# Will this change to a Trainium2 kernel pass its check?

The kernel runs 3 model parts in a row (sdxl, openelm, qwen317) on the 8 cores of one Trainium2 chip. It is written with Tile and Bass and kept as a source tree under src/, which a build step joins into one file. The check builds it, runs it in the instruction-level simulator with the race detector on, and compares the outputs with a reference. The source before the change passes.

## The change

~~~diff
--- a/src/common/stream.py
+++ b/src/common/stream.py
@@ -6,8 +6,6 @@
 def in_columns(tensor, part, source, n=2):
     width = source.shape[-1] // n
     return [(tensor, part[..., width * i:width * i + width], source[..., width * i:width * i + width]) for i in range(n)]
-def by_row(tensor, part, source):
-    return [(tensor, part[:, :, j], source[:, :, j]) for j in range(source.shape[2])]
 class Stream:
     def __init__(self, k, loads):
         self.k, self.loads, self.i = k, loads, 0
--- a/src/openelm/ffn.py
+++ b/src/openelm/ffn.py
@@ -3,7 +3,7 @@
 from src.common.kernel import Act
 from src.common.matmul import gated, partial_sums
 from src.common.order import section
-from src.common.warm import paced, warm
+from src.common.warm import warm
 from src.openelm.config import KT, ROWS, SENT, TOKENS
 from src.qwen317 import rows as intake
 def up(s, banks):
@@ -36,8 +36,7 @@
     with section(k, "openelm_ffn") as s:
         s.act.eng.preload_act_table(Act.Silu)
         intake.start(s)
-        warm(s, 3, "e_ffn")
-        paced(s, 5, "e_ffn")
+        warm(s, 1, "e_ffn")
         s.dve.did(s.dve.eng.memset(t["e_hid"][64:128, len(ROWS) - 1, :], 0.0))
         banks = Banks(s, "e_ffn")
         ready = up(s, banks)
--- a/src/qwen317/config.py
+++ b/src/qwen317/config.py
@@ -1,5 +1,6 @@
 EPS = 1e-6
 KT = 16
+ORDER = [8 * a + 4 * g + j for a in range(2) for j in range(4) for g in range(2)]
 HALF = 384
 HIDDEN = 6
 
--- a/src/qwen317/ffn.py
+++ b/src/qwen317/ffn.py
@@ -6,18 +6,18 @@
 from src.common.order import section
 from src.common.outputs import store
 from src.common.warm import paced, warm
-from src.qwen317.config import HALF, HIDDEN, KT
+from src.qwen317.config import HALF, HIDDEN, ORDER
 def gains(s):
     t = s.k.t
     src = t["q_hR"][:].rearrange("p r (j q n) -> p j q r n", j=4, q=3)
-    out = []
-    for i in range(16):
+    out = {}
+    for n, i in enumerate(ORDER):
         q, j = i // 4, i % 4
         dst, g = t["q_hT"][:, i, :].rearrange("p (r n) -> p r n", r=8), vec(s.k, "qwen317_g_m", 4 * j + q)
-        if i % 2:
-            out.append((s.act, s.act.did(s.act.eng.activation(dst, src[:, j, q % 3], Act.Copy, scale=g))))
+        if n % 2:
+            out[i] = s.act, s.act.did(s.act.eng.activation(dst, src[:, j, q % 3], Act.Copy, scale=g))
         else:
-            out.append((s.dve, s.dve.did(s.dve.eng.tensor_scalar(out=dst, in0=src[:, j, q % 3], scalar1=g, scalar2=None, op0=Alu.mult))))
+            out[i] = s.dve, s.dve.did(s.dve.eng.tensor_scalar(out=dst, in0=src[:, j, q % 3], scalar1=g, scalar2=None, op0=Alu.mult))
     return out
 def up(s, ready):
     k, t, pe, dve = s.k, s.k.t, s.pe, s.dve
@@ -25,10 +25,10 @@
     banks = t.banks("q_ffn", "gated")
     def products(a):
         cols = slice(HALF * a, HALF * a + HALF)
-        for i in range(KT):
+        for i in ORDER:
             pe.wait(*ready[i])
             for ps, w in zip(banks[2 * a:2 * a + 2], ("q_wg", "q_wu")):
-                inst = pe.eng.matmul(ps[:, 0:HALF], t["q_hT"][:, i, :], t[f"{w}{i // 8}"][:, i % 8, cols], start=i == 0, stop=i == KT - 1)
+                inst = pe.eng.matmul(ps[:, 0:HALF], t["q_hT"][:, i, :], t[f"{w}{4 * (i // 8) + i % 4}"][:, i % 8 // 4, cols], start=i == ORDER[0], stop=i == ORDER[-1])
         counts.append(pe.did(inst))
     def hidden(a):
         cols = slice(HALF * a, HALF * a + HALF)
@@ -71,9 +71,9 @@
         s.seal(s.act, s.dve)
         warm(s, 5, "q_ffn")
         paced(s, 7, "q_ffn")
-        s.touch(t.bank("q_ffn", "spare"), "q_wg0", "q_wu0", "q_wg1")
+        s.touch(t.bank("q_ffn", "spare"), *(f"q_wg{i}" for i in range(8)), "q_wu0", "q_wu1")
         down(s, *up(s, gains(s)))
-        s.finished(s.pe, t["q_hT"], t["q_wg0"], t["q_wg1"], t["q_wu0"], t["q_wu1"], t["q_hn"], t["q_hid"], t["q_wdn0"], t["q_wdn1"], t["ident"])
+        s.finished(s.pe, t["q_hT"], *(t[f"q_w{n}{i}"] for n in "gu" for i in range(8)), t["q_hn"], t["q_hid"], t["q_wdn0"], t["q_wdn1"], t["ident"])
         others = k.pair[0], k.pair[2], k.pair[3]
         s.finished(s.act, t["q_hR"], t["q_hT"], t["vecs1"], t["q_sil"], t["epsc"], *others)
         s.finished(s.dve, t["q_hR"], t["q_hT"], t["vecs1"], t["q_sil"], t["q_hn"], t["q_hid"], *others)
--- a/src/qwen317/intake.py
+++ b/src/qwen317/intake.py
@@ -18,8 +18,7 @@
         v, m = rms_turn(s, ps, n, t["ste"], t.bank("q_intake", "small"), t.bank("q_intake", "turned"), EPS, "q_intake")
         out = t["q_hS"][:].rearrange("p (j q) n -> p j q n", j=4)
         dve.wait(pe, m)
-        for j in range(4):
-            n = dve.did(dve.eng.tensor_copy(out[:, j], v[:, j, 0:96].rearrange("p (q n) -> p q n", q=3)[:, :, 0:16]))
+        n = dve.did(dve.eng.tensor_copy(out, v[:, :, 0:96].rearrange("p j (q n) -> p j q n", q=3)[:, :, :, 0:16]))
         s.ready(dve, n, t["q_hS"])
         s.ready(s.act, ffn.total(s), t["y1"])
         dve.wait(pe)
--- a/src/qwen317/loads.py
+++ b/src/qwen317/loads.py
@@ -1,12 +1,12 @@
-from src.common.stream import by_row, in_columns, runs
+from src.common.stream import in_columns, runs
 def loads(k):
     t, ins = k.t, k.ins
     out = {}
-    for i in range(2):
-        for n in ("gate", "up"):
-            w, dst = runs(ins["qwen317_w_" + n], 4, 4), t[f"q_w{n[0]}{i}"]
-            for j, load in enumerate(by_row(dst, dst[:].rearrange("p (g j) n -> p g j n", j=4), w[:, 2 * i:2 * i + 2])):
-                out[f"q_{n}{4 * i + j}"] = [load]
+    for n in ("gate", "up"):
+        w = runs(ins["qwen317_w_" + n], 4, 4)
+        for i in range(8):
+            dst = t[f"q_w{n[0]}{i}"]
+            out[f"q_{n}{i}"] = [(dst, dst[:], w[:, 2 * (i // 4):2 * (i // 4) + 2, i % 4])]
     w = ins["qwen317_w_down"].rearrange("(a p b) n -> a p b n", a=2, b=3)
     for a in range(2):
         for i, load in enumerate(in_columns(t[f"q_wdn{a}"], t[f"q_wdn{a}"][:], w[a])):
--- a/src/qwen317/plan.py
+++ b/src/qwen317/plan.py
@@ -5,8 +5,8 @@
     "q_sum": [("sums", (2, 3), ()), ("spare", (4,), ())],
 }
 REGIONS = [
-    *((f"q_wg{i}", 12288 * i, [128, 8, 768], BF16, "s_rs", "q_ffn") for i in range(2)),
-    *((f"q_wu{i}", 24576 + 12288 * i, [128, 8, 768], BF16, "e_ag", "q_ffn") for i in range(2)),
+    *((f"q_wg{i}", 3072 * i, [128, 2, 768], BF16, "s_rs", "q_ffn") for i in range(8)),
+    *((f"q_wu{i}", 24576 + 3072 * i, [128, 2, 768], BF16, "e_ag", "q_ffn") for i in range(8)),
     *((f"q_wdn{a}", 105472 + 12288 * a, [128, 3, 2048], BF16, "e_rs", "q_ffn") for a in range(2)),
     ("pickQ", 211136, [128, 64], F32, "s_ffn", "q_sum"),
     ("q_hR", 147456, [128, 8, 192], BF16, "q_ag", "q_ffn"),
--- a/src/schedule.py
+++ b/src/schedule.py
@@ -32,12 +32,12 @@
             send_next()
             with section(k, "sums") as s:
                 consts.make_sums(s)
-        stream.go("gate0", sent=["opS0a", "opS0b", "opS0c", "opS1a", "opS1b", "ckvS"])
+        stream.go("gate0", "gate1", sent=["opS0a", "opS0b", "opS0c", "opS1a", "opS1b", "ckvS"])
         cross_kv.halves(k)
         with cross.exchange(k) as exchange:
             rows.first(k)
             exchange.rows()
-            stream.go("gate1", "up0", got=["h2Ra", "h2Rb"], behind=True)
+            stream.go("up0", got=["h2Ra", "h2Rb"], behind=True)
             cross.run(k)
             exchange.sums()
             stream.go("up1", sent=["coS0", "coS1"], got=["coR0", "coR1"])
@@ -47,19 +47,19 @@
             stream.go("down0", "down1", "e_qkv", "e_wo0", "e_wo1", "e_gate", sent=["h3Sa"])
             ffn.run(k)
             exchange.hidden_sums()
-            stream.go("e_wo2", "e_up", sent=["rsS0", "rsS1", "rsS2", "rsS3a", "rsS3b"])
+            stream.go("e_wo2", *q("gate", 0, 1), sent=["rsS0", "rsS1", "rsS2", "rsS3a", "rsS3b"])
             hand_over.run(k)
             exchange.keys()
-            stream.go("e_down", *q("gate", 0, 2), sent=["e_kvS"])
+            stream.go("e_up", "e_down", *q("gate", 1, 2), sent=["e_kvS"])
             e_attn.run(k)
             exchange.next_gather()
         with e_ffn.exchange(k):
-            stream.go(*q("gate", 2, 8), *q("up", 0, 2), sent=["e_hSa", "e_hSb"])
+            stream.go(*q("gate", 2, 8), *q("up", 0, 1), sent=["e_hSa", "e_hSb"])
             e_ffn.run(k)
-        stream.go(*q("up", 2, 6), sent=["e_rsS0", "e_rsS1a", "e_rsS1b"])
+        stream.go(*q("up", 1, 3), sent=["e_rsS0", "e_rsS1a", "e_rsS1b"])
         q_intake.run(k)
         q_ffn.gather(k)
-        stream.go(*q("up", 6, 8), *q("down", 0, 4), behind=True)
+        stream.go(*q("up", 3, 8), *q("down", 0, 4), behind=True)
         q_intake.store_out(k)
         q_ffn.run(k)
         q_ffn.exchange(k)
--- a/src/sdxl/attn.py
+++ b/src/sdxl/attn.py
@@ -106,14 +106,17 @@
         put = source.take()
         warm(s, 3, "attn", "idle", cut=2)
         heads.turn(8)
+        s.pe.wait(s.act, max(put, heads.exp[9]))
+        heads.project(0, (0,), (2,))
+        heads.project(1, (0,), (0, 1))
         heads.mix(1)
         heads.turn(9)
-        s.pe.wait(s.act, max(put, heads.exp[9]))
-        heads.project(0, (0,), (2,))
+        heads.project(0, (1,))
         heads.mix(2)
-        heads.project(0, (1,))
+        heads.project(1, (1,), (0, 1))
         heads.project(0, (2,))
-        heads.project(1, (0, 1, 2))
+        heads.project(1, (2,), (0, 1))
+        heads.project(1, (0, 1, 2), (2, 3))
         warm(s, 2, "attn", "idle", cut=2)
         s.finished(s.pe, "qT", "kTo", "kTr", "qT2", "kTo2", "kTr2", "vo", "vr", "P", "PT", "ident", "mixS", "s_wo", "memT", "s_wckv")
         s.seal(s.act, s.dve)
~~~

## Review

The first question is which files src/ holds, so that the placement, stream, and section code touched by the change can be found.

~~~text
$ wc -l src/*
     1 src/NAME
   206 src/build.py
    43 src/common/arena.py
    13 src/common/banks.py
   117 src/common/consts.py
    76 src/common/exchange.py
    64 src/common/fold.py
    18 src/common/kernel.py
    34 src/common/matmul.py
    63 src/common/order.py
    11 src/common/outputs.py
    11 src/common/peers.py
    32 src/common/quarter.py
    26 src/common/setup.py
    16 src/common/softmax.py
    35 src/common/stream.py
    17 src/common/warm.py
    14 src/main.py
    75 src/openelm/attn.py
     7 src/openelm/config.py
    62 src/openelm/ffn.py
    36 src/openelm/hand_over.py
    14 src/openelm/loads.py
    51 src/openelm/plan.py
    74 src/openelm/qkv.py
    32 src/openelm/rows.py
    30 src/openelm/tables.py
     4 src/qwen317/config.py
   109 src/qwen317/ffn.py
    36 src/qwen317/intake.py
    14 src/qwen317/loads.py
    21 src/qwen317/plan.py
    11 src/qwen317/rows.py
    66 src/schedule.py
   124 src/sdxl/attn.py
    11 src/sdxl/config.py
   151 src/sdxl/cross.py
    38 src/sdxl/cross_kv.py
    78 src/sdxl/ffn.py
    53 src/sdxl/ln1.py
    22 src/sdxl/loads.py
    71 src/sdxl/plan.py
    58 src/sdxl/qkv.py
    62 src/sdxl/rows.py
  2107 total
~~~

The listing gave src/common/order.py at 63 lines. How do section, touch, seal, ready and finished order accesses, and what does each wait on?

~~~text
$ cat -n src/common/order.py | sed -n '1,63p'
1	from contextlib import contextmanager
2	from concourse import mybir
3	class Lane:
4	    def __init__(self, name, eng, sem):
5	        self.name, self.eng, self.sem = name, eng, sem
6	        self.start()
7	    def start(self):
8	        self.n, self.seen = 0, {}
9	    def did(self, inst):
10	        inst.then_inc(self.sem, 1)
11	        self.n += 1
12	        return self.n
13	    def wait(self, lane, n=None):
14	        n = lane.n if n is None else n
15	        if self.seen.get(lane.name, 0) < n:
16	            self.eng.wait_ge(lane.sem, n)
17	            self.seen[lane.name] = n
18	    def copy(self, out, src, scale=None):
19	        if self.name == "act":
20	            return self.did(self.eng.copy(out, src) if scale is None else self.eng.activation(out, src, mybir.ActivationFunctionType.Copy, scale=scale))
21	        if scale is None:
22	            return self.did(self.eng.tensor_copy(out, src))
23	        return self.did(self.eng.tensor_scalar(out=out, in0=src, scalar1=scale, scalar2=None, op0=mybir.AluOpType.mult))
24	    def take(self, pe, n, out, src, scale=None):
25	        self.wait(pe, n)
26	        return self.copy(out, src, scale)
27	class Section:
28	    def __init__(self, k, done):
29	        self.k, self.done, self.last, self.sealed = k, done, [], []
30	        self.pe, self.act, self.dve, self.pool = (k.lanes[n] for n in ("pe", "act", "dve", "pool"))
31	        for lane in k.lanes.values():
32	            lane.start()
33	    def ready(self, lane, n, *tensors):
34	        self.done.setdefault((lane.sem, n), []).extend(t[:] for t in tensors)
35	    def finished(self, lane, *tensors):
36	        self.last.append((lane, [self.k.t[t] if isinstance(t, str) else t for t in tensors]))
37	    def early(self, lane, *parts):
38	        for part in parts:
39	            if lane.name == "act":
40	                lane.did(lane.eng.copy(part, self.k.t["epsc"][0:part.shape[0], 0:1]))
41	            else:
42	                lane.did(lane.eng.memset(part, 0.0))
43	        lane.wait(lane)
44	    def touch(self, bank, *tensors):
45	        for t in tensors:
46	            col = self.k.t[t][:, 0, 0:1]
47	            self.pe.eng.matmul(bank[0:1, 0:1], col, col, start=True, stop=True)
48	    def seal(self, *lanes):
49	        self.sealed += lanes
50	    def close(self):
51	        for lane in self.sealed:
52	            mark = self.k.t["seal_" + lane.name]
53	            lane.did(lane.eng.copy(mark[:], self.k.t["epsc"][0:1, 0:1]) if lane.name == "act" else lane.eng.memset(mark[:], 0.0))
54	            self.finished(lane, mark)
55	        for lane, tensors in self.last:
56	            self.ready(lane, lane.n, *tensors)
57	@contextmanager
58	def section(k, name):
59	    done = {}
60	    with k.tc.tile_critical(name=name, done=done):
61	        s = Section(k, done)
62	        yield s
63	        s.close()
~~~

In src/sdxl/attn.py, which banks and counts do turn, project and mix use, and what does each wait on?

~~~text
$ cat -n src/sdxl/attn.py | sed -n '1,78p'
1	from src.common.arena import BF16
2	from src.common.consts import make_pairs
3	from src.common.exchange import around, pieces_to_owners
4	from src.common.order import section
5	from src.common.softmax import divide, exponentials, minus_max
6	from src.common.warm import warm
7	from src.sdxl import cross_kv
8	from src.sdxl.config import SLOTS
9	CHUNKS = ((("opS0a", 0, 0, 512), ("opS0b", 0, 512, 512), ("opS0c", 0, 1024, 256)),
10	          (("opS1a", 0, 0, 512), ("opS1a", 512, 512, 128), ("opS1b", 0, 640, 512), ("opS1b", 512, 1152, 128)))
11	class Heads:
12	    def __init__(self, s):
13	        self.s = s
14	        self.exp, self.norm, self.turned, self.put, self.mixes = {}, {}, {}, {}, {}
15	    def cols(self, u):
16	        st = self.s.k.t["st2"]
17	        return st[:, 3 * u:3 * u + 1], st[:, 3 * u + 1:3 * u + 2], st[:, 3 * u + 2:3 * u + 3]
18	    def scores(self, u):
19	        s, t = self.s, self.s.k.t
20	        hd, j = u // 2, u % 2
21	        i, rows, cols = hd // 2, slice(64 * (hd % 2), 64 * (hd % 2) + 64), slice(128 * j, 128 * j + 128)
22	        q, *keys = (t[x][:] for x in ("qT2", "kTo2", "kTr2")) if hd == 4 else (t[x][rows, i, :] for x in ("qT", "kTo", "kTr"))
23	        ps, (nmax, tot, _) = t.bank("attn", "scores", u % 2), self.cols(u)
24	        if u > 1:
25	            s.pe.wait(s.act, self.exp[u - 2])
26	        for half in range(2):
27	            inst = s.pe.eng.matmul(ps[:, 256 * half:256 * half + 256], q[:, cols], keys[half], start=True, stop=True)
28	        n = minus_max(s, s.pe.did(inst), ps, nmax)
29	        if u >= 4:
30	            s.act.wait(s.pe, self.turned[u - 4])
31	        self.exp[u] = exponentials(s, n, [ps], [t["P"][:, u % 4, :]], nmax, tot)
32	    def normalize(self, u):
33	        _, tot, inv = self.cols(u)
34	        self.norm[u] = divide(self.s, self.exp[u], [self.s.k.t["P"][:, u % 4, :]], tot, inv)
35	    def turn(self, u):
36	        s, t, hd, j = self.s, self.s.k.t, u // 2, u % 2
37	        pt = t.bank("attn", "turned", hd % 2).bitcast(BF16).rearrange("p (k n) -> p k n", k=4)
38	        s.pe.wait(s.dve, self.norm[u])
39	        if hd >= 2:
40	            s.pe.wait(*self.put[hd - 2])
41	        for kt in range(4):
42	            inst = s.pe.eng.transpose(pt[:, kt, 128 * j:128 * j + 128], t["P"][:, u % 4, 128 * kt:128 * kt + 128], t["ident"][:, :])
43	        self.turned[u] = s.pe.did(inst)
44	        if hd == 4:
45	            lane, cols = (s.act, s.dve)[j], slice(128 * j, 128 * j + 128)
46	            n = lane.take(s.pe, self.turned[u], t["PT"][:, 2, :, cols], pt[:, :, cols])
47	            if j:
48	                self.put[hd] = lane, n
49	            else:
50	                s.pe.wait(lane, n)
51	        elif j:
52	            lane = s.dve if hd % 2 else s.act
53	            if hd >= 2:
54	                lane.wait(s.pe, self.mixed)
55	            self.put[hd] = lane, lane.take(s.pe, self.turned[u], t["PT"][:, hd % 2], pt)
56	    def mix(self, i):
57	        s, t, m = self.s, self.s.k.t, SLOTS[i]
58	        heads = range(2 * i, 2 * i + m // 64)
59	        for hd in heads:
60	            s.pe.wait(*self.put[hd])
61	        if i:
62	            s.pe.wait(s.act, self.mixes[i - 1])
63	        mp = t.bank("attn", "mixed", i)[:, 0:256]
64	        for kt in range(4):
65	            v = (t["vo"], t["vr"])[kt // 2][:, kt % 2, :]
66	            for hd in heads:
67	                p = 64 * (hd % 2)
68	                inst = s.pe.eng.matmul(mp[p:p + 64, :], v[:, 64 * hd:64 * hd + 64], t["PT"][:, (0, 1, 0, 1, 2)[hd], kt, :], start=kt == 0, stop=kt == 3)
69	        self.mixed = s.pe.did(inst)
70	        order = lambda ap, axes: ap.rearrange(f"p ({axes}) -> p r m t", r=8, m=2)
71	        self.mixes[i] = s.act.take(s.pe, self.mixed, order(t["mixS"][0:m, i, :], "m r t"), order(mp[0:m, :], "r m t"))
72	    def project(self, m, slots, only=range(4)):
73	        s, t = self.s, self.s.k.t
74	        for n, (ps, (name, at, a, width)) in enumerate(zip(t.banks("attn", f"out{m}"), CHUNKS[m])):
75	            if n not in only:
76	                continue
77	            for i in slots:
78	                s.pe.wait(s.act, self.mixes[i])
~~~

The second half of src/sdxl/attn.py holds the reordered calls. What stands before heads.turn(8) and after the last project?

~~~text
$ cat -n src/sdxl/attn.py | sed -n '78,124p'
78	                s.pe.wait(s.act, self.mixes[i])
79	                inst = s.pe.eng.matmul(ps[:, 0:width], t["mixS"][:, i, 128 * m:128 * m + 128], t["s_wo"][:, i, a:a + width], start=i == 0, stop=i == 2)
80	            if slots[-1] == 2:
81	                lane = (s.dve, s.act)[(n + m) % 2]
82	                s.ready(lane, lane.take(s.pe, s.pe.did(inst), t[name][:, at:at + width], ps[:, 0:width]), t[name])
83	def run(k):
84	    t = k.t
85	    with section(k, "attn") as s:
86	        s.early(s.act, t["st2"][:, 1:2], t["P"][:, 0, 0:1])
87	        s.early(s.dve, t["st2"][:, 0:1])
88	        make_pairs(s)
89	        heads, source = Heads(s), cross_kv.Products(s)
90	        heads.scores(0)
91	        heads.scores(1)
92	        warm(s, 7, "attn", cut=4)
93	        heads.normalize(0)
94	        for u in range(2, 10):
95	            heads.scores(u)
96	            if u < 4:
97	                warm(s, 1 + u % 2, "attn")
98	            source.go((0, 0, 0, 3, 3, 3, 2, 3, 2, 0)[u])
99	            if u > 7:
100	                heads.project(0, (0,), (u - 8,))
101	            heads.normalize(u - 1)
102	            heads.turn(u - 2)
103	            if u == 6:
104	                heads.mix(0)
105	        heads.normalize(9)
106	        put = source.take()
107	        warm(s, 3, "attn", "idle", cut=2)
108	        heads.turn(8)
109	        heads.mix(1)
110	        heads.turn(9)
111	        s.pe.wait(s.act, max(put, heads.exp[9]))
112	        heads.project(0, (0,), (2,))
113	        heads.mix(2)
114	        heads.project(0, (1,))
115	        heads.project(0, (2,))
116	        heads.project(1, (0, 1, 2))
117	        warm(s, 2, "attn", "idle", cut=2)
118	        s.finished(s.pe, "qT", "kTo", "kTr", "qT2", "kTo2", "kTr2", "vo", "vr", "P", "PT", "ident", "mixS", "s_wo", "memT", "s_wckv")
119	        s.seal(s.act, s.dve)
120	        s.finished(s.act, "P", "PT", "mixS", "st2", "epsc", *k.pair)
121	        s.finished(s.dve, "P", "PT", "st2", *k.pair)
122	def exchange(k):
123	    t = k.t
124	    return around(k, [cross_kv.sends(k)] + pieces_to_owners([(t["opR0"], [(512 * i, t["opS0" + c]) for i, c in enumerate("abc")]), (t["opR1"], [(0, t["opS1a"]), (640, t["opS1b"])])]))
~~~

The printed lines of src/sdxl/attn.py show project and mix taking banks by name from the plan; the change starts out1 before mix(1) and turn(9). Which PSUM banks do out1, turned, scores, mixed and idle hold in src/sdxl/plan.py?

~~~text
$ cat -n src/sdxl/plan.py | sed -n '1,71p'
1	from src.common.arena import F32, BF16
2	BANKS = {
3	    "ln1": [("turned", (0, 1, 2), ()), ("vectors", (7,), ()), ("spare", (6,), ())],
4	    "qkv": [("spare", (6,), ()), ("k", (4, 5), ()), ("v", (7, 0), ()), ("q", (1, 2), ()), ("last", (3,), ()), ("mem", (4, 5), ("k",))],
5	    "attn": [("scores", (0, 1), ()), ("turned", (2, 3), ()), ("mixed", (4, 4, 4), ()), ("spare", (7,), ()), ("product", (6,), ()),
6	             ("out0", (5, 7, 6), ("product", "spare")), ("out1", (0, 1, 3, 2), ("scores", "turned")), ("idle", (4,), ("mixed",))],
7	    "rows": [("sums", (0, 1), ()), ("spread", (2, 3, 4, 5), ()), ("small", (2,), ("spread",)),
8	             ("keys_turned", (7,), ()), ("turned", (3, 2, 7), ("spread", "small", "keys_turned")), ("next", (4, 5), ("spread",)), ("spare", (6,), ())],
9	    "cross": [("next", (4, 5), ()), ("queries", (6, 7, 6, 7), ()), ("scores", (0, 1, 2, 3), ()), ("spare", (7,), ("queries",)),
10	              ("turned", (0, 1, 2, 3), ("scores",)), ("mixed", (6, 7, 6, 7), ("queries", "spare")), ("theirs", (2, 3), ("turned",))],
11	    "ffn": [("spare", (7,), ()), ("vectors", (6,), ()), ("ring", tuple(range(8)), ("spare", "vectors"))],
12	}
13	REGIONS = [
14	    ("s_wq", 0, [128, 10, 320], BF16, "setup", "s_self"),
15	    ("s_wk", 6400, [128, 10, 320], BF16, "setup", "s_self"),
16	    ("s_wv", 12800, [128, 10, 320], BF16, "setup", "s_self"),
17	    ("s_wckv", 19200, [128, 2, 16, 160], BF16, "setup", "s_self"),
18	    ("s_wo", 29440, [128, 3, 1280], BF16, "setup", "s_self"),
19	    *((f"opS0{c}", 47360 + 1024 * i, [128, n], BF16, "s_self", "s_mix") for i, (c, n) in enumerate(zip("abc", (512, 512, 256)))),
20	    *((f"opS1{c}", 49920 + 1280 * i, [128, 640], BF16, "s_self", "s_mix") for i, c in enumerate("ab")),
21	    ("s_wcq", 60160, [128, 10, 640], BF16, "setup", "s_rows"),
22	    ("s_wco", 72960, [128, 5, 1280], BF16, "setup", "s_rows"),
23	    ("s_wg", 0, [128, 10, 640], BF16, "s_mix", "s_ffn"),
24	    ("s_wu", 12800, [128, 10, 640], BF16, "s_mix", "s_ffn"),
25	    ("s_wdn", 111360, [128, 5, 1280], BF16, "s_mix", "s_ffn"),
26	    ("stl", 105088, [128, 20], F32, "s_rows", "s_rows"),
27	    ("resid", 133376, [128, 640], F32, "s_oproj", "end"),
28	    ("rows7", 135936, [128, 640], BF16, "setup", "e_in"),
29	    ("norm4", 25600, [128, 4, 640], BF16, "s_rows", "s_rows"),
30	    ("xg", 105472, [128, 640], F32, "s_rows", "s_rows"),
31	    *((f"opR{m}", 37120 + 2560 * m, [128, 1280], BF16, "s_self", "s_oproj") for m in range(2)),
32	    ("ckvR", 141312, [128, 8, 320], BF16, "s_self", "s_mix"),
33	    *((f"h3R{c}", a, [128, 8, 128 * n], BF16, "s_oproj", "s_ffn") for c, a, n in (("a", 146432, 1), ("b", 148480, 2), ("c", 152576, 2))),
34	    ("rsRa", 156672, [128, 3840], BF16, "s_oproj", "e_in"),
35	    ("rsRb", 164352, [128, 1280], BF16, "s_oproj", "e_in"),
36	    ("y0R", 166912, [128, 8, 640], BF16, "s_oproj", "end"),
37	    *((f"x{j}", 156672 + 2560 * j, [128, 1280], BF16, "setup", "s_self") for j in range(2)),
38	    *((f"xn{j}", 161792 + 2560 * j, [128, 1280], BF16, "s_self", "s_self") for j in range(2)),
39	    ("st1", 132608, [128, 64], F32, "s_self", "s_self"),
40	    ("st2", 132864, [128, 30], F32, "s_self", "s_self"),
41	    ("hT", 177152, [128, 10, 256], BF16, "s_self", "s_self"),
42	    *((name, a, [128, 2, 256], BF16, "s_self", "s_self") for name, a in (("qT", 187392), ("kTo", 188928), ("kTr", 190464))),
43	    *((name, a, [64, 256], BF16, "s_self", "s_self") for name, a in (("qT2", 188416), ("kTo2", 189952), ("kTr2", 191488))),
44	    ("vo", 192000, [128, 2, 320], BF16, "s_self", "s_self"),
45	    ("vr", 193280, [128, 2, 320], BF16, "s_self", "s_self"),
46	    ("P", 194560, [128, 4, 512], BF16, "s_self", "s_self"),
47	    ("PT", 198656, [128, 3, 4, 256], BF16, "s_self", "s_self"),
48	    ("mixS", 52480, [128, 3, 256], BF16, "setup", "s_self"),
49	    ("xr", 204800, [128, 640], BF16, "setup", "s_oproj"),
50	    ("mem", 111360, [128, 2048], BF16, "setup", "s_self"),
51	    ("memT", 115456, [128, 16, 128], BF16, "s_self", "s_self"),
52	    ("ckvS", 138752, [128, 320], BF16, "s_self", "s_mix"),
53	    ("ckT", 92160 + 1280, [128, 5, 128], BF16, "s_rows", "s_rows"),
54	    ("c_xn", 94720, [128, 640], BF16, "s_rows", "s_rows"),
55	    *((f"{n}H", 90880 + 1280 * i, [128, 640], BF16, "s_oproj", "s_rows") for i, n in enumerate(("ck", "cv"))),
56	    *((f"h2{x}a", 85760 + 1280 * i, [128, 2, 3, 64], BF16, "s_rows", "s_rows") for i, x in enumerate("SR")),
57	    *((f"h2{x}b", 86528 + 1280 * i, [128, 2, 2, 64], BF16, "s_rows", "s_rows") for i, x in enumerate("SR")),
58	    *((f"co{x}{b}", 88320 + 640 * (2 * i + b), [128, 320], BF16, "s_rows", "s_rows") for i, x in enumerate("SR") for b in range(2)),
59	    ("cqT", 96000, [128, 10, 64], BF16, "s_rows", "s_rows"),
60	    ("cmT", 97280, [128, 10, 64], BF16, "s_rows", "s_rows"),
61	    ("cP", 98560, [128, 10, 128], BF16, "s_rows", "s_rows"),
62	    ("cPT", 101120, [128, 10, 128], BF16, "s_rows", "s_rows"),
63	    ("stc", 103680, [128, 32], F32, "s_rows", "s_rows"),
64	    ("f_xn", 103808, [128, 640], BF16, "s_rows", "s_rows"),
65	    *((f"h3S{c}", a, [128, 2, n, 64], BF16, "s_rows", "s_ag") for c, a, n in (("a", 139776, 1), ("b", 140032, 2), ("c", 140544, 2))),
66	    ("hid", 187392, [128, 5, 512], BF16, "s_ffn", "s_ffn"),
67	    ("gel", 192512, [128, 2, 512], BF16, "s_ffn", "s_ffn"),
68	    *((f"rsS{m}", 194560 + 2560 * m, [128, 1280], BF16, "s_ffn", "s_rs") for m in range(3)),
69	    *((f"rsS3{c}", 202240 + 1280 * i, [128, 640], BF16, "s_ffn", "s_rs") for i, c in enumerate("ab")),
70	    ("y0", 204800, [128, 640], BF16, "e_in", "end"),
71	]
~~~

The diff alters the gate and up products and the touch list. How does src/qwen317/ffn.py use the tiles, the banks and the lanes?

~~~text
$ cat -n src/qwen317/ffn.py | sed -n '1,80p'
1	from src.common.arena import BF16
2	from src.common.consts import vec
3	from src.common.exchange import ALL, all_gather, issue, to_owners, to_rank_zero
4	from src.common.kernel import Act, Alu
5	from src.common.matmul import accumulate, gated
6	from src.common.order import section
7	from src.common.outputs import store
8	from src.common.warm import paced, warm
9	from src.qwen317.config import HALF, HIDDEN, KT
10	def gains(s):
11	    t = s.k.t
12	    src = t["q_hR"][:].rearrange("p r (j q n) -> p j q r n", j=4, q=3)
13	    out = []
14	    for i in range(16):
15	        q, j = i // 4, i % 4
16	        dst, g = t["q_hT"][:, i, :].rearrange("p (r n) -> p r n", r=8), vec(s.k, "qwen317_g_m", 4 * j + q)
17	        if i % 2:
18	            out.append((s.act, s.act.did(s.act.eng.activation(dst, src[:, j, q % 3], Act.Copy, scale=g))))
19	        else:
20	            out.append((s.dve, s.dve.did(s.dve.eng.tensor_scalar(out=dst, in0=src[:, j, q % 3], scalar1=g, scalar2=None, op0=Alu.mult))))
21	    return out
22	def up(s, ready):
23	    k, t, pe, dve = s.k, s.k.t, s.pe, s.dve
24	    counts, done = [], {}
25	    banks = t.banks("q_ffn", "gated")
26	    def products(a):
27	        cols = slice(HALF * a, HALF * a + HALF)
28	        for i in range(KT):
29	            pe.wait(*ready[i])
30	            for ps, w in zip(banks[2 * a:2 * a + 2], ("q_wg", "q_wu")):
31	                inst = pe.eng.matmul(ps[:, 0:HALF], t["q_hT"][:, i, :], t[f"{w}{i // 8}"][:, i % 8, cols], start=i == 0, stop=i == KT - 1)
32	        counts.append(pe.did(inst))
33	    def hidden(a):
34	        cols = slice(HALF * a, HALF * a + HALF)
35	        gate, up_ = ((None, ps[:, 0:HALF], counts[a]) for ps in banks[2 * a:2 * a + 2])
36	        n = gated(s, None, gate, up_, t["q_sil"][:, a, :], 0, t["q_hn"][:, cols], Act.Silu)
37	        pe.wait(dve, n)
38	        if a:
39	            s.ready(dve, n, k.pair[1])
40	        ps = t.bank("q_ffn", "turned", a).bitcast(BF16)[:, 0:HALF].rearrange("p (b n) -> p b n", b=3)
41	        for b in range(3):
42	            inst = pe.eng.transpose(ps[:, b, :], t["q_hn"][:, HALF * a + b:HALF * a + HALF:3], t["ident"][:, :])
43	        n = dve.take(pe, pe.did(inst), t["q_hid"][:, 3 * a:3 * a + 3, :], ps)
44	        done.update({3 * a + b: (dve, n) for b in range(3)})
45	    products(0)
46	    products(1)
47	    s.touch(t.bank("q_ffn", "spare"), "q_wdn0")
48	    hidden(0)
49	    return done, lambda: hidden(1)
50	def down(s, ready, second):
51	    t, half = s.k.t, HIDDEN // 2
52	    banks = [t.bank("q_ffn", "down", n) for n in range(4)]
53	    part = lambda n, steps, **ends: accumulate(s, banks[n], lambda i: t["q_hid"][:, i, :], lambda i: t[f"q_wdn{i // half}"][:, i % half, 512 * n:512 * n + 512],
54	                                               steps, ready=ready, **ends)
55	    part(0, range(half), last=False)
56	    second()
57	    for n in range(1, 4):
58	        part(n, range(half), last=False)
59	    for n in range(4):
60	        lane, out = (s.dve, s.act)[n % 2], t[f"q_rsS{n}"]
61	        s.ready(lane, lane.take(s.pe, part(n, range(half, HIDDEN), first=False), out[:], banks[n]), out)
62	def gather(k):
63	    t = k.t
64	    all_gather(k, [(t["q_hR"][:], t["q_hS"][:].rearrange("p a n -> p (a n)"))], 4, output=(t["y1R"], t["y1"]))
65	def run(k):
66	    t = k.t
67	    with section(k, "qwen_ffn") as s:
68	        s.act.eng.preload_act_table(Act.Silu)
69	        s.early(s.act, t["q_hT"][:, 1, 0:1], t["q_sil"][:, 0, 0:1])
70	        s.early(s.dve, t["q_hT"][:, 0, 0:1], t["q_hn"][:, 0:1])
71	        s.seal(s.act, s.dve)
72	        warm(s, 5, "q_ffn")
73	        paced(s, 7, "q_ffn")
74	        s.touch(t.bank("q_ffn", "spare"), "q_wg0", "q_wu0", "q_wg1")
75	        down(s, *up(s, gains(s)))
76	        s.finished(s.pe, t["q_hT"], t["q_wg0"], t["q_wg1"], t["q_wu0"], t["q_wu1"], t["q_hn"], t["q_hid"], t["q_wdn0"], t["q_wdn1"], t["ident"])
77	        others = k.pair[0], k.pair[2], k.pair[3]
78	        s.finished(s.act, t["q_hR"], t["q_hT"], t["vecs1"], t["q_sil"], t["epsc"], *others)
79	        s.finished(s.dve, t["q_hR"], t["q_hT"], t["vecs1"], t["q_sil"], t["q_hn"], t["q_hid"], *others)
80	def exchange(k):
~~~

out1 uses banks 0 and 1 (scores) and 3 and 2 (turned), and mix(2) still precedes the writes to 3 and 2. In qwen317/ffn.py, lines 69 and 70 write early into q_hT columns 1 and 0 on act and dve, and the change gives column 1 to dve. Which docs pages describe done= and what orders accesses inside a critical section?

~~~text
$ grep -rnE 'done=|inside a (tile_)?critical|critical (section|body)' docs
(library or docs, not printed)
~~~

Lines 31 and 32 of order.py start every lane count at zero per section, and early (lines 37 to 43) waits its own lane. What do warm and paced in src/common/warm.py issue, and do they carry any wait?

~~~text
$ cat -n src/common/warm.py | sed -n '1,17p'
1	def warm(s, n, stage, use="spare", cut=1):
2	    ident, width = s.k.t["ident"], 4 // cut
3	    moving = ident[:, :].unsqueeze(1).broadcast_to([128, width, 128])
4	    bank = s.k.t.bank(stage, use)[:, 0:128 * width]
5	    for _ in range(n * cut):
6	        s.pe.eng.matmul(bank, ident[:, :], moving, start=True, stop=True)
7	def beat(s, lane, stage, n=1, use="spare"):
8	    s.pe.wait(lane)
9	    warm(s, n, stage, use)
10	def paced(s, n, stage, use="spare"):
11	    t, act, before = s.k.t, s.act, [0, 0]
12	    for i in range(n):
13	        act.wait(act, before.pop(0))
14	        before.append(act.n + 1)
15	        act.did(act.eng.copy(t["pace"][:, 256 * (i % 2):256 * (i % 2) + 256], t["epsc"][0:1, 0:1].broadcast_to([1, 256])))
16	        beat(s, act, stage, use=use)
17	    s.finished(act, "pace", "epsc")
~~~

warm issues no wait of its own; paced issues act copies into pace and PE waits on act. In src/qwen317/plan.py, which first and last steps and offsets do the q tiles have, and which banks does the q_ffn stage use?

~~~text
$ cat -n src/qwen317/plan.py | sed -n '1,21p'
1	from src.common.arena import F32, BF16
2	BANKS = {
3	    "q_intake": [("sums", (0,), ()), ("small", (3,), ()), ("turned", (4,), ()), ("spare", (5,), ())],
4	    "q_ffn": [("gated", (0, 1, 2, 3), ()), ("turned", (4, 5), ()), ("spare", (7,), ()), ("down", (6, 7, 0, 1), ("gated", "spare"))],
5	    "q_sum": [("sums", (2, 3), ()), ("spare", (4,), ())],
6	}
7	REGIONS = [
8	    *((f"q_wg{i}", 12288 * i, [128, 8, 768], BF16, "s_rs", "q_ffn") for i in range(2)),
9	    *((f"q_wu{i}", 24576 + 12288 * i, [128, 8, 768], BF16, "e_ag", "q_ffn") for i in range(2)),
10	    *((f"q_wdn{a}", 105472 + 12288 * a, [128, 3, 2048], BF16, "e_rs", "q_ffn") for a in range(2)),
11	    ("pickQ", 211136, [128, 64], F32, "s_ffn", "q_sum"),
12	    ("q_hR", 147456, [128, 8, 192], BF16, "q_ag", "q_ffn"),
13	    ("q_rsR", 156672, [128, 2048], BF16, "q_rs", "q_sum"),
14	    ("y2R", 53248, [64, 8, 512], BF16, "q_ffn", "end"),
15	    ("q_hS", 178176, [128, 12, 16], BF16, "q_in", "q_ag"),
16	    ("q_hT", 179200, [128, 16, 128], BF16, "q_ffn", "q_ffn"),
17	    ("q_sil", 183296, [128, 2, 384], BF16, "q_ffn", "q_ffn"),
18	    ("q_hn", 184832, [128, 768], BF16, "q_ffn", "q_ffn"),
19	    ("q_hid", 187392, [128, 6, 128], BF16, "q_ffn", "q_ffn"),
20	    *((f"q_rsS{n}", 194560 + 1024 * n, [128, 512], BF16, "q_ffn", "q_rs") for n in range(4)),
21	]
~~~

The grep in docs/ pointed to docs/trainium-docs/programming-models/02-tile.md lines 118 to 160. With done=, does anything order two engines inside the section?

~~~text
$ cat -n docs/trainium-docs/programming-models/02-tile.md | sed -n '116,172p'
(library or docs, not printed)
~~~

02-tile.md states that Tile puts no waits between the instructions of a section's body, and that ordering them among themselves is left to the kernel. Does vec in src/common/consts.py, called inside gains, issue any wait?

~~~text
$ grep -rnE 'def vec|return .*vecs|vecs1' src/common/consts.py
18:    ("vecs1", 132032, [128, 50], F32, "s_ffn", "end"),
114:def vec(k, name, i=0, n=1):
117:    return k.t[f"vecs{group}"][:, col + i:col + i + n]
~~~

src/common/matmul.py holds gated, which src/qwen317/ffn.py calls. Do its lines wait on explicit counts, and could they order dve behind act before the gains?

~~~text
$ cat -n src/common/matmul.py | sed -n '1,34p'
1	from src.common.kernel import Alu
2	def accumulate(s, ps, lhs, rhs, steps, first=True, last=True, ready=None):
3	    steps = list(steps)
4	    for i in steps:
5	        if ready:
6	            s.pe.wait(*ready[i])
7	        inst = s.pe.eng.matmul(ps, lhs(i), rhs(i), start=first and i == steps[0], stop=last and i == steps[-1])
8	    return s.pe.did(inst) if last else None
9	def gated(s, banks, gate, up, tmp, free, out, func, gate_bias=None, up_bias=None):
10	    act, dve, (gq, gp, g), (uq, up_, u) = s.act, s.dve, gate, up
11	    act.wait(s.pe, g)
12	    act.wait(dve, free)
13	    a = act.did(act.eng.activation(tmp, gp, func, **({} if gate_bias is None else dict(bias=gate_bias))))
14	    dve.wait(s.pe, u)
15	    dve.wait(act, a)
16	    if up_bias is None:
17	        n = dve.did(dve.eng.tensor_tensor(out=out, in0=up_, in1=tmp, op=Alu.mult))
18	    else:
19	        n = dve.did(dve.eng.scalar_tensor_tensor(out=out, in0=up_, scalar=up_bias, in1=tmp, op0=Alu.add, op1=Alu.mult))
20	    if banks:
21	        banks.read(gq, act, a)
22	        banks.read(uq, dve, n)
23	    return n
24	def partial_sums(s, banks, lhs, w, steps, ready, pieces, lanes):
25	    for m, c0, out in pieces:
26	        used = {}
27	        for n, a in enumerate(range(0, out.shape[-1], 512)):
28	            width = min(512, out.shape[-1] - a)
29	            q, ps = banks.take()
30	            c = accumulate(s, ps[:, 0:width], lambda i: lhs(i, m), lambda i: w(i)[:, c0 + a:c0 + a + width], steps, ready=ready)
31	            lane = lanes[n % len(lanes)]
32	            used[lane.name] = banks.read(q, lane, lane.take(s.pe, c, out[:, a:a + width], ps[:, 0:width]))
33	        for lane, c in used.values():
34	            s.ready(lane, c, out)
~~~

gated places explicit waits only after the products. vec returns a slice and issues nothing. Left open: the detector's exact rule for two unordered SBUF writes was not read. The question now is whether the unordered writes to q_hT column 1 are reported.

## Verdict

1. src/qwen317/ffn.py line 69 lets act write q_hT[:, 1, 0:1] early; line 70 lets dve write q_hT[:, 0, 0:1]. Before, gains gave odd i to act and even i to dve, so each engine rewrote its own column, behind its own early wait (order.py line 43).
2. ORDER starts 0, 4, 1, 5, and gains now splits by position n. Column 1 stands at n = 2 and goes to dve. Between act's early copy and dve's write no wait stands: early waits its own lane, paced issues act copies and PE waits on act, vec only slices, and gated waits later. Tile puts no waits between the instructions of a section's body. This write pair likely fires.
3. attn: out1 uses banks 0, 1, 3, 2. Banks 0 and 1 are scores, guarded by exp[9]; banks 3 and 2 are turned and are written after mix(2), which waits put[4]. put precedes the moved wait and its product is already issued, so no cycle.
4. Weights: tile 4a+j, slice g holds row group 2a+g, run j, as the load writes. Values agree. Eight tiles of 3072 bytes cover the old 24576 bytes.
5. Open: the detector's SBUF rule was not read. The heaviest risk is step 2, a data race.

Forecast: data race.

## The check

~~~text
tile_stack_sdxl_openelm_qwen317.py: 42 modules, 1944 lines
E   concourse.bass_interp.WorkerRaceCondition: Worker process crashed during simulation: 1 (exit code 1), 2 (exit code 1), 4 (exit code 1), 5 (exit code 1), 6 (exit code 1), 7 (exit code 1)
E   Worker 1 raised bass_rust.RaceCondition: Single-core race (core 0)
E   WRITE(timed_kernel/q_hT_260) without proper synchronization with prior op WRITE(timed_kernel/q_hT_260) which is Activation instruction #140, but this WRITE is only synchronized with Activation instructions through #137.
E   Prior Instruction I-7418 : ACT TensorCopy wait:S[lane_act]>=139 out=[dt.bfloat16@timed_kernel/q_hT_260_set+128:[[2048, 128], [1, 1]]] in=[dt.float32@timed_kernel/epsc_101_set:[[2, 128], [1, 1]]]  update:S[lane_act]++1 layer=timed_kernel
E   Current Instruction I-7467 : DVE TensorScalarPtr out=[dt.bfloat16@timed_kernel/q_hT_260_set+128:[[2048, 128], [1, 128]]] in=[dt.bfloat16@timed_kernel/q_hR_256_set+48:[[1536, 128], [192, 8], [1, 16]], dt.float32@timed_kernel/vecs1_98_set+38:[[50, 128], [1, 1]]] op0=AluOpType.mult reverse0=False op1=AluOpType.bypass reverse1=False apply_transpose=False is_tensor_scalar_addr=False is_scalar_tensor_tensor=False is_tensor_tensor_scan=False negate_second_output=False  update:S[lane_dve]++1 layer=timed_kernel
E   Prior WRITE AP: PhysicalAccessPattern(ap=[[2048, 128], [1, 1]], offset=128, dtype=dt.bfloat16, dynamic_ap_info=None, memref='timed_kernel/q_hT_260', memsetref='timed_kernel/q_hT_260_set', shape_register=None, bass_ap=None)
E   Current WRITE AP: PhysicalAccessPattern(ap=[[2048, 128], [1, 128]], offset=128, dtype=dt.bfloat16, dynamic_ap_info=None, memref='timed_kernel/q_hT_260', memsetref='timed_kernel/q_hT_260_set', shape_register=None, bass_ap=None)
E   Shadow view of prior WRITE:2056
E   Shadow view of current WRITE:195
E   Prior Instruction Traceback:
E     File "test_sim_stack_sdxl_openelm_qwen317.py", line 1161, in test_tile_stack_sdxl_openelm_qwen317
E       _rtest()
E     File "test_sim_stack_sdxl_openelm_qwen317.py", line 867, in test_tile_stack_sdxl_openelm_qwen317
E       _ret = tile_stack_sdxl_openelm_qwen317_kernel(tc, ins, outs)
E     File "src/main.py:14, in tile_stack_sdxl_openelm_qwen317_kernel
E       schedule__run(common_kernel__Kernel(tc, ins, outs, schedule__STEPS))
E     File "src/schedule.py:64, in schedule__run
E       qwen317_ffn__run(k)
E     File "src/qwen317/ffn.py:69, in qwen317_ffn__run
E       s.early(s.act, t["q_hT"][:, 1, 0:1], t["q_sil"][:, 0, 0:1])
E     File "src/common/order.py:40, in early
E       lane.did(lane.eng.copy(part, self.k.t["epsc"][0:part.shape[0], 0:1]))
E   Current Instruction Traceback:
E     File "test_sim_stack_sdxl_openelm_qwen317.py", line 1161, in test_tile_stack_sdxl_openelm_qwen317
E       _rtest()
E     File "test_sim_stack_sdxl_openelm_qwen317.py", line 867, in test_tile_stack_sdxl_openelm_qwen317
E       _ret = tile_stack_sdxl_openelm_qwen317_kernel(tc, ins, outs)
E     File "src/main.py:14, in tile_stack_sdxl_openelm_qwen317_kernel
E       schedule__run(common_kernel__Kernel(tc, ins, outs, schedule__STEPS))
E     File "src/schedule.py:64, in schedule__run
E       qwen317_ffn__run(k)
E     File "src/qwen317/ffn.py:75, in qwen317_ffn__run
E       qwen317_ffn__down(s, *qwen317_ffn__up(s, qwen317_ffn__gains(s)))
E     File "src/qwen317/ffn.py:20, in qwen317_ffn__gains
E       out[i] = s.dve, s.dve.did(s.dve.eng.tensor_scalar(out=dst, in0=src[:, j, q % 3], scalar1=g, scalar2=None, op0=common_kernel__Alu.mult))
E   caused by RuntimeError: in instruction I-7467: OpDebugInfo(OpDebugInfoData { op_name: None, tensorizer_id: None, filename: Some("tile_stack_sdxl_openelm_qwen317.py"), lineno: Some(1110), bass_funcname: Some("qwen317_ffn__gains"), kernel_name: Some("test_tile_stack_sdxl_openelm_qwen317:timed_kernel"), 
E   (The other workers' errors are in this exception's `raised`, and on stderr.)
1 failed
~~~

## Finding the cause

The detector reported the unordered writes to q_hT column 1, which answers whether this pair is reported. The message names act's early copy at line 69 and dve's gain at line 20 of src/qwen317/ffn.py. Does moving the early copy to the first column that act itself writes pass the check?

The message names a write to q_hT at element offset 128, which is column 1, by DVE from gains (src/qwen317/ffn.py line 20) after an ACT write from line 69 through early (src/common/order.py line 40). DVE is ordered behind ACT only through instruction #137, and the early copy is #140. Tile adds no waits between the instructions of the section's body. Before the change gains gave odd i to act, so column 1 was act's own and its early wait covered it. The change picks the engine by the position n in ORDER = 0, 4, 1, 5 and so on; column 1 has n = 2 and goes to dve, and column 4, with n = 1, is act's first. Line 69 still names column 1.

~~~diff
--- a/src/qwen317/ffn.py
+++ b/src/qwen317/ffn.py
@@ -66,7 +66,7 @@
     t = k.t
     with section(k, "qwen_ffn") as s:
         s.act.eng.preload_act_table(Act.Silu)
-        s.early(s.act, t["q_hT"][:, 1, 0:1], t["q_sil"][:, 0, 0:1])
+        s.early(s.act, t["q_hT"][:, ORDER[1], 0:1], t["q_sil"][:, 0, 0:1])
         s.early(s.dve, t["q_hT"][:, 0, 0:1], t["q_hn"][:, 0:1])
         s.seal(s.act, s.dve)
         warm(s, 5, "q_ffn")
~~~

The check likely passes. Act's early copy then falls on column 4, which act rewrites itself at n = 1 behind its own wait, and dve's early memset stays on column 0, which dve rewrites at n = 0. The new load order and matmul order keep the values.

~~~text
tile_stack_sdxl_openelm_qwen317.py: 42 modules, 1944 lines
Relative error of output 0 in the simulator: 4.930e-03
Relative error of output 1 in the simulator: 6.193e-03
Relative error of output 2 in the simulator: 7.274e-03
1 passed
~~~

## Why

In src/qwen317/ffn.py, line 69 has act write q_hT[:, 1, 0:1] early, and early in src/common/order.py then makes act wait for its own lane alone. The change lets gains pick the engine by position n in ORDER, so column 1, at n = 2, goes to dve, and gains makes dve wait for nothing. The check reported a RaceCondition between these two writes: dve was synchronized with Activation instructions only through #137, and the early copy is #140. Moving that copy to column ORDER[1], which is 4, was the single edit, and that run passed. In the source before the change and in the version that passed, each engine's early q_hT column was one it wrote itself in gains; in the version that failed, act's early column was written by dve there.

Read before the verdict: src/common/order.py:1-63, src/sdxl/attn.py:1-78, src/sdxl/attn.py:78-124, src/sdxl/plan.py:1-71, src/qwen317/ffn.py:1-80, src/common/warm.py:1-17, src/qwen317/plan.py:1-21, docs/trainium-docs/programming-models/02-tile.md:116-172, src/common/matmul.py:1-34.
